# Will this change to a Trainium2 kernel pass its check?

The kernel runs 3 model parts in a row (whispe, codegen350, persimmon) on the 8 cores of one Trainium2 chip. It is written with Tile and Bass and kept as a source tree under src/, which a build step joins into one file. The check builds it, runs it in the instruction-level simulator with the race detector on, and compares the outputs with a reference. The source before the change passes.

## The change

~~~diff
--- a/src/whispe/norm_a.py
+++ b/src/whispe/norm_a.py
@@ -4,7 +4,7 @@
 from src.whispe.config import TILES
 PER = BLOCK // P
 BANKS = ((4, 5), (6, 7))
-ON_ACT = (1, 3)
+ON_ACT = (1,)
 FIRST, NEXT = 3.3, 0.85
 def load(kit):
     x = kit.ins["whispe_x"]
~~~

## Review

The diff shortens ON_ACT in src/whispe/norm_a.py from (1, 3) to (1,). Where is ON_ACT used, and which engines does membership of index 3 select?

~~~text
$ cat -n src/whispe/norm_a.py | sed -n '1,70p'
1	from src.common.dims import ACTF, ALU, BF16, BLOCK, KT, P, WIDTH
2	from src.common.norms import Norm, halves
3	from src.common.planner import ACT, DVE, PE, POOL, Op, act, dve
4	from src.whispe.config import TILES
5	PER = BLOCK // P
6	BANKS = ((4, 5), (6, 7))
7	ON_ACT = (1, 3)
8	FIRST, NEXT = 3.3, 0.85
9	def load(kit):
10	    x = kit.ins["whispe_x"]
11	    kit.live.x = [kit.sb("whispe.x") for _ in range(TILES)]
12	    for t, tile in enumerate(kit.live.x):
13	        kit.stream.fetch(tile, [(tile[:], x[t * P : (t + 1) * P, :])], kit.nc.sync)
14	    kit.live.h = kit.sb("whispe.h")
15	class Tile:
16	    def __init__(self, kit, t, block):
17	        self.kit, self.t, self.block, self.x = kit, t, block, kit.live.x[t]
18	        self.norm, self.n = Norm(kit, "whispe.ln", 0, P), kit.sb("whispe.n")
19	    def flip(self):
20	        t = self.t % PER
21	        for k in range(KT):
22	            out = self.block.banks()[k // 4][:, k % 4, t * P : (t + 1) * P]
23	            self.kit.nc.tensor.transpose(out, self.n[:, k * P : (k + 1) * P], self.kit.consts.eye)
24	    def ops(self):
25	        norm, x, n, at, rank = self.norm, self.x[:], self.n[:], FIRST + NEXT * self.t, self.t
26	        if self.t in ON_ACT:
27	            a = Op(ACT, act(WIDTH), lambda: norm.total(x, n), [], rank, ready=at)
28	            b = Op(POOL, 0.2, lambda: norm.center_sum(WIDTH), [a], rank)
29	            c = Op(ACT, act(WIDTH), lambda: norm.squares(x, n), [b], rank)
30	            d = Op(POOL, 0.3, lambda: norm.spread(WIDTH), [c], rank)
31	            out, last, center = [a, b, c, d], d, Op(ACT, act(WIDTH), lambda: norm.center_act(n, x), [], rank)
32	        else:
33	            last = Op(DVE, 1.55, lambda: norm.stats(halves(x)), [], rank, ready=at)
34	            out, center = [last], Op(DVE, 0.5, lambda: norm.center(n, x), [], rank)
35	        root = Op(POOL, 0.75, norm.root, [last], rank)
36	        center.after = [root]
37	        self.root = root
38	        self.flipped = Op(PE, 0.9, self.flip, [center], rank)
39	        return out + [root, center, self.flipped]
40	class Block:
41	    def __init__(self, kit, j):
42	        self.kit, self.j, self.ps = kit, j, None
43	        self.tiles = [Tile(kit, t, self) for t in range(PER * j, PER * (j + 1))]
44	    def banks(self):
45	        if not self.ps:
46	            self.ps = [self.kit.ps("whispe.turn", [b], (P, 4, BLOCK), dtype=BF16) for b in BANKS[self.j % 2]]
47	        return self.ps
48	    def put(self, k):
49	        nc, out = self.kit.nc, self.kit.live.h[:, k, self.j * BLOCK : (self.j + 1) * BLOCK]
50	        src, g, b = self.ps[k // 4][:, k % 4, :], self.kit.vecs.col("whispe_g_a", k), self.kit.vecs.col("whispe_b_a", k)
51	        if k // 4:
52	            nc.vector.tensor_scalar(out, src, g, b, ALU.mult, ALU.add)
53	        else:
54	            nc.scalar.activation(out, src, ACTF.Identity, bias=b, scale=g)
55	    def ops(self, needs):
56	        out = [op for t in self.tiles for op in t.ops()]
57	        flips = [t.flipped for t in self.tiles]
58	        self.roots = [t.root for t in self.tiles]
59	        self.puts = [Op(DVE if k // 4 else ACT, dve(BLOCK) if k // 4 else act(BLOCK), lambda k=k: self.put(k), flips + needs, PER * self.j + 1) for k in range(KT)]
60	        return out + self.puts
~~~

Lines 26-34 show that index 3 moves from ACT/POOL statistics (total, center_sum, squares, spread, center_act) to DVE stats and center. Norm is imported from src/common/norms.py on line 2. What does each method write, and do stats and center leave the same mean and scale for root?

~~~text
$ cat -n src/common/norms.py | sed -n '1,75p'
1	from src.common.dims import ACTF, ALU, COLS, EPS
2	def halves(x):
3	    return [x[:, c : c + COLS] for c in range(0, x.shape[1], COLS)]
4	class Norm:
5	    def __init__(self, kit, name, lo, hi):
6	        self.kit, self.lo, self.hi = kit, lo, hi
7	        self.raw, self.mv = kit.sb(name + ".raw"), kit.sb(name + ".mv")
8	        self.mean, self.var, self.eps, self.neg, self.rstd, self.shift = (self.mv[lo:hi, i : i + 1] for i in range(6))
9	    def stats(self, parts):
10	        for c, part in enumerate(parts):
11	            self.part(c, part)
12	        self.whole()
13	    def part(self, c, x):
14	        self.kit.nc.vector.bn_stats(self.raw[self.lo : self.hi, c, :], x)
15	    def whole(self):
16	        nc, rows = self.kit.nc, slice(self.lo, self.hi)
17	        nc.vector.bn_aggr(self.mv[rows, 0:2], self.raw[rows])
18	        nc.vector.tensor_scalar(self.eps, self.var, EPS, None, ALU.add)
19	    def total(self, x, junk):
20	        self.kit.nc.scalar.activation(junk, x, ACTF.Identity, accum_out=self.mean)
21	    def center_sum(self, n):
22	        self.kit.nc.gpsimd.tensor_scalar(self.neg, self.mean, -1.0 / n, None, ALU.mult)
23	    def squares(self, x, junk):
24	        self.kit.nc.scalar.activation(junk, x, ACTF.Square, bias=self.neg, accum_out=self.var)
25	    def spread(self, n):
26	        self.kit.nc.gpsimd.tensor_scalar(self.eps, self.var, 1.0 / n, EPS, ALU.mult, ALU.add)
27	        self.kit.nc.gpsimd.tensor_scalar(self.mean, self.neg, -1.0, None, ALU.mult)
28	    def root(self):
29	        nc = self.kit.nc
30	        nc.gpsimd.tensor_tensor(self.rstd, self.eps, self.kit.consts.power[self.lo : self.hi, :], ALU.pow)
31	        nc.gpsimd.tensor_scalar(self.shift, self.mean, self.rstd, -1.0, ALU.mult, ALU.mult)
32	    def center(self, out, x):
33	        self.kit.nc.vector.tensor_scalar(out, x, self.mean, self.rstd, ALU.subtract, ALU.mult)
34	    def center_act(self, out, x):
35	        self.kit.nc.scalar.activation(out, x, ACTF.Identity, bias=self.shift, scale=self.rstd)
~~~

Lines 9-35 of norms.py show both paths filling eps, mean and then rstd and shift; the DVE path also uses raw, one slot per half, and the ACT/POOL path uses neg and writes junk into n. The hazards are the memory of ln.raw, now live for tile 3, n written later or earlier, and engine order. Where are whispe.ln.raw, whispe.ln.mv, whispe.n and whispe.turn placed?

~~~text
$ grep -rnE 'whispe[._](ln|n|x|h|turn)\b|ON_ACT|norm_a' src
src/whispe/norm_a.py:7:ON_ACT = (1, 3)
src/whispe/norm_a.py:10:    x = kit.ins["whispe_x"]
src/whispe/norm_a.py:11:    kit.live.x = [kit.sb("whispe.x") for _ in range(TILES)]
src/whispe/norm_a.py:14:    kit.live.h = kit.sb("whispe.h")
src/whispe/norm_a.py:18:        self.norm, self.n = Norm(kit, "whispe.ln", 0, P), kit.sb("whispe.n")
src/whispe/norm_a.py:26:        if self.t in ON_ACT:
src/whispe/norm_a.py:46:            self.ps = [self.kit.ps("whispe.turn", [b], (P, 4, BLOCK), dtype=BF16) for b in BANKS[self.j % 2]]
src/whispe/plan.py:8:    Buf("whispe.x", (P, WIDTH), BF16, BEGIN, BEGIN, TILES),
src/whispe/plan.py:9:    Buf("whispe.n", (P, WIDTH), BF16, BEGIN, BEGIN, 4),
src/whispe/plan.py:10:    Buf("whispe.ln.raw", (P, 2, 6), F32, BEGIN, BEGIN, TILES),
src/whispe/plan.py:11:    Buf("whispe.ln.mv", (P, 6), F32, BEGIN, BEGIN, TILES),
src/whispe/plan.py:12:    Buf("whispe.h", (P, KT, TOKENS), BF16, BEGIN, BEGIN),
src/whispe/begin.py:4:from src.whispe import attend, norm_a, out_proj, qkv
src/whispe/begin.py:10:    norm_a.load(kit)
src/whispe/begin.py:26:        block = norm_a.Block(kit, j)
src/whispe/out_proj.py:19:    rows = kit.ins["whispe_x"][bass.ds(kit.live.pid * HALF + t * P, HALF), :]
~~~

The same norms.py lines leave the order of the operations to the Op lists, which norm_a.py builds for whispe.ln; Op comes from src/common/planner.py by line 3 of norm_a.py. How does the planner order operations on an engine, and can its order contradict dependencies?

~~~text
$ cat -n src/common/planner.py | sed -n '1,75p'
1	from collections import defaultdict
2	from dataclasses import dataclass, field
3	PE, ACT, DVE, POOL, SP, NET = "PE", "ACT", "DVE", "POOL", "SP", "NET"
4	HOP = 0.08
5	TABLE = 1.3
6	def pe(*columns):
7	    return sum(n / 1950 + 0.01 for n in columns)
8	def act(n, count=1):
9	    return count * (0.2 + n * 0.00083)
10	def dve(n, count=1):
11	    return count * (0.08 + n * 0.00104)
12	def net(megabytes):
13	    return 3.5 + 3 * megabytes
14	@dataclass(eq=False)
15	class Op:
16	    engine: str
17	    cost: float
18	    emit: object
19	    after: list = field(default_factory=list)
20	    rank: float = 0.0
21	    patience: float = 0.0
22	    pool: str = None
23	    frees: list = field(default_factory=list)
24	    ready: float = 0.0
25	    behind: list = field(default_factory=list)
26	def order(ops, pools):
27	    end, begun, busy, takes, freed_by = {}, {}, defaultdict(float), defaultdict(list), {}
28	    for op in ops:
29	        for taker in op.frees:
30	            freed_by[taker] = op
31	    left, out = list(ops), []
32	    def start(op):
33	        if any(a not in end for a in op.after + op.behind):
34	            return None
35	        at = max([busy[op.engine], op.ready] + [begun[a] + 0.01 for a in op.behind] + [end[a] + (HOP if a.engine != op.engine else 0.0) for a in op.after])
36	        if op.pool and len(takes[op.pool]) >= pools[op.pool]:
37	            last = freed_by[takes[op.pool][-pools[op.pool]]]
38	            if last not in end:
39	                return None
40	            at = max(at, end[last] + HOP)
41	        return at
42	    while left:
43	        starts = [(at + op.patience, op.rank, at, i) for i, op in enumerate(left) if (at := start(op)) is not None]
44	        assert starts, "the stage's work waits for itself"
45	        _, _, at, i = min(starts)
46	        op = left.pop(i)
47	        begun[op], end[op] = at, at + op.cost
48	        busy[op.engine] = end[op]
49	        if op.pool:
50	            takes[op.pool].append(op)
51	        out.append((at, op))
52	    out.sort(key=lambda x: x[0])
53	    return out, max(end.values())
54	def emit(ops, pools):
55	    ordered, length = order(ops, pools)
56	    for _, op in ordered:
57	        op.emit()
58	    print("PLAN", len(ops), round(length, 2))
59	    return length
~~~

The grep showed plan.py giving whispe.ln.raw and whispe.ln.mv TILES slots each but whispe.n 4 slots; planner lines 26-57 order ops by modelled time, honouring after and behind. begin.py line 26 builds the Blocks. How many are built, which ops join theirs, and are Tiles built before any op is emitted?

~~~text
$ cat -n src/whispe/begin.py | sed -n '1,70p'
1	from src.codegen350 import angles
2	from src.common import planner, softmax
3	from src.common.planner import PE, POOL, Op
4	from src.whispe import attend, norm_a, out_proj, qkv
5	from src.whispe.config import BLOCKS, TILES
6	AHEAD = 11
7	def loads(kit, rest):
8	    nc = kit.nc
9	    out_proj.begin(kit)
10	    norm_a.load(kit)
11	    kit.stream.pump(1)
12	    b_v = kit.live.b_v = kit.sb("whispe.b_v")
13	    kit.stream.fetch(b_v, [(b_v[:], kit.ins["whispe_b_v"][:].partition_broadcast(128))], nc.sync)
14	    kit.stream.pump(2)
15	    kit.consts.load(kit, "early")
16	    rest.load(nc.sync)
17	    angles.load(kit, nc.sync)
18	    kit.stream.pump(2)
19	    out_proj.load(kit)
20	    kit.stream.pump(AHEAD - 4)
21	def run(kit, first, channel):
22	    softmax.operands(kit, "whispe", kit.nc.vector.memset)
23	    ops = [Op(PE, 0.4, lambda: first.turn(0), ready=5.0, rank=1.5)]
24	    queries, keys, values = [], [], []
25	    for j in range(BLOCKS):
26	        block = norm_a.Block(kit, j)
27	        ops += block.ops(ops[:1])
28	        mine, q, k, v = qkv.block(kit, j, block.puts)
29	        ops += mine
30	        queries.append(q)
31	        keys += k
32	        values += v
33	        roots = block.roots
34	    ones = Op(POOL, 1.6, lambda: softmax.ones(kit, kit.nc.gpsimd.memset), list(roots), 25)
35	    ops.append(ones)
36	    for t in range(TILES):
37	        ops.append(Op(POOL, 1.1 if t else 6.0, lambda t=t: out_proj.own_rows(kit, t), [ones], 30))
38	    keys.append(ones)
39	    planner.emit(ops + attend.ops(kit, channel, queries, keys, values), attend.SHAPE.pools())
~~~

The grep placed the normalisation buffers at lines 8-12 of src/whispe/plan.py, all from BEGIN to BEGIN. What else lies in that stage, and with what slot counts?

~~~text
$ cat -n src/whispe/plan.py | sed -n '1,50p'
1	from src.common.arena import Buf
2	from src.common.dims import BF16, BLOCK, CORES, F32, KT, P, WIDTH
3	from src.common.heads import PITCH
4	from src.whispe.config import ROWS, TILES, TOKENS
5	STAGES = ["whispe.begin", "whispe.out", "whispe.ffn"]
6	BEGIN, OUT, FFN = STAGES
7	BUFS = [
8	    Buf("whispe.x", (P, WIDTH), BF16, BEGIN, BEGIN, TILES),
9	    Buf("whispe.n", (P, WIDTH), BF16, BEGIN, BEGIN, 4),
10	    Buf("whispe.ln.raw", (P, 2, 6), F32, BEGIN, BEGIN, TILES),
11	    Buf("whispe.ln.mv", (P, 6), F32, BEGIN, BEGIN, TILES),
12	    Buf("whispe.h", (P, KT, TOKENS), BF16, BEGIN, BEGIN),
13	    Buf("whispe.b_v", (P, P), BF16, BEGIN, BEGIN),
14	    *[Buf(f"whispe.{x}{h}", (P, TOKENS), BF16, BEGIN, BEGIN) for x in "qk" for h in range(2)],
15	    Buf("whispe.v", (P, TILES, 2, PITCH), BF16, BEGIN, BEGIN),
16	    Buf("whispe.neg", (P, 2), BF16, BEGIN, BEGIN, 6),
17	    Buf("whispe.max", (P, 2), F32, BEGIN, BEGIN, 12),
18	    Buf("whispe.p", (P, 2, BLOCK), BF16, BEGIN, BEGIN, 9),
19	    Buf("whispe.rec", (P, 4, 1), F32, BEGIN, BEGIN, 4),
20	    Buf("whispe.rows", (P, 2, P), BF16, BEGIN, BEGIN, 3),
21	    Buf("whispe.mixed", (ROWS, CORES, P), BF16, BEGIN, OUT),
22	    Buf("whispe.mix", (P, KT, ROWS), BF16, OUT, OUT),
23	    Buf("whispe.xo", (ROWS + 1, WIDTH), BF16, BEGIN, OUT),
24	    Buf("whispe.hi", (ROWS + 1, WIDTH), BF16, BEGIN, FFN),
25	    Buf("whispe.lo", (ROWS, WIDTH), BF16, BEGIN, FFN),
26	    Buf("whispe.lnm.raw", (ROWS, 2, 6), F32, OUT, OUT),
27	    Buf("whispe.lnm.mv", (ROWS, 6), F32, OUT, OUT),
28	    Buf("whispe.n2", (ROWS, WIDTH), BF16, OUT, OUT),
29	    Buf("whispe.h2", (P, KT, ROWS), BF16, OUT, FFN),
30	    Buf("whispe.hid", (P, 4, ROWS), BF16, FFN, FFN, 3),
31	]
~~~

Slots of whispe.n number 4 and of whispe.ln.raw TILES by the earlier grep, and both are taken through kit.sb, in norm_a.py line 18 and norms.py line 7. What are TILES, BLOCK, P, WIDTH and COLS, and where is kit.sb defined?

~~~text
$ grep -rnE '^(TILES|BLOCK|P|WIDTH|COLS|HALF|TOKENS|KT)\b.*=|, TILES|def (sb|ps|place|layout|pool|fetch|col)\b|class (Buf|Kit|Stream|Memory|Vecs)|^P, |TILES =|BEGIN\b.*=' src
src/common/kit.py:4:class Kit:
src/common/kit.py:15:    def sb(self, name):
src/common/kit.py:17:    def ps(self, name, banks, shape, **kw):
src/common/arena.py:6:class Buf:
src/common/dims.py:2:P = 128
src/common/dims.py:5:BLOCK = 256
src/common/dims.py:6:HALF = P // CORES
src/common/dims.py:8:WIDTH = 1024
src/common/dims.py:9:KT = WIDTH // P
src/common/dims.py:11:COLS = 512
src/common/vecs.py:5:class Vecs:
src/common/vecs.py:26:    def col(self, name, k=0):
src/common/vecs.py:39:    def col(self, name, k=0):
src/common/stream.py:20:class Stream:
src/common/stream.py:24:    def fetch(self, tile, pairs, queue, gate=None):
src/whispe/config.py:3:TOKENS = 768
src/whispe/config.py:6:TILES = TOKENS // P
src/whispe/plan.py:4:from src.whispe.config import ROWS, TILES, TOKENS
src/whispe/plan.py:6:BEGIN, OUT, FFN = STAGES
src/whispe/plan.py:8:    Buf("whispe.x", (P, WIDTH), BF16, BEGIN, BEGIN, TILES),
src/whispe/plan.py:10:    Buf("whispe.ln.raw", (P, 2, 6), F32, BEGIN, BEGIN, TILES),
src/whispe/plan.py:11:    Buf("whispe.ln.mv", (P, 6), F32, BEGIN, BEGIN, TILES),
src/whispe/plan.py:15:    Buf("whispe.v", (P, TILES, 2, PITCH), BF16, BEGIN, BEGIN),
src/whispe/finish.py:3:from src.whispe.config import ROWS, TILES
src/whispe/begin.py:5:from src.whispe.config import BLOCKS, TILES
src/build.py:181:    def place(name):
src/codegen350/config.py:3:TOKENS = 512
src/codegen350/config.py:6:TILES = TOKENS // P
src/codegen350/plan.py:1:from src.codegen350.config import BLOCKS, HT, ROWS, TILES, TOKENS
src/codegen350/plan.py:13:    Buf("codegen350.all", (P, TILES, WIDTH), BF16, "whispe.ffn", RUN),
src/codegen350/plan.py:15:    Buf("codegen350.angles", (P, 2, TILES, ROT // 2), BF16, "whispe.begin", EARLY),
src/codegen350/plan.py:22:    Buf("codegen350.v", (P, TILES, 2, PITCH), BF16, "whispe.ffn", RUN),
src/codegen350/finish.py:1:from src.codegen350.config import ROWS, TILES
src/codegen350/finish.py:25:    for t in range(TILES // 2 * j, TILES // 2 * (j + 1)):
~~~

TILES is 768/128 = 6 and BLOCK // P = 2, so three Blocks; begin.py constructs each Block's Tiles before emit at line 39, and whispe.n has 4 slots for 6 tiles, while ln.raw has 6. The grep puts kit.sb and kit.ps in src/common/kit.py. How do they take slots and banks?

~~~text
$ cat -n src/common/kit.py | sed -n '1,60p'
1	from types import SimpleNamespace
2	from src.common.arena import Arena
3	from src.common.stream import Stream
4	class Kit:
5	    def __init__(self, tc, ins, outs, bufs, stages, loads):
6	        self.tc, self.nc, self.ins, self.outs = tc, tc.nc, ins, outs
7	        self.arena = Arena(tc, bufs, stages)
8	        self.stream = Stream(self, loads)
9	        self.live = SimpleNamespace()
10	        self.sems = {}
11	    def sem(self, name):
12	        if name not in self.sems:
13	            self.sems[name] = self.tc.alloc_semaphore(name.replace(".", "_"))
14	        return self.sems[name]
15	    def sb(self, name):
16	        return self.arena.take(name)
17	    def ps(self, name, banks, shape, **kw):
18	        return self.arena.turn_of(name, banks, shape, **kw)
~~~

The planner reorders by modelled time and begin.py line 28 joins qkv.block to each Block's puts. Turn banks (4,5) are taken by Blocks 0 and 2 and (6,7) by Block 1. Which banks, slots and engines do the qkv operations take, and after what?

~~~text
$ cat -n src/whispe/qkv.py | sed -n '1,70p'
1	from src.common.dims import ACTF, ALU, BLOCK, HEAD, KT, P
2	from src.common.planner import ACT, DVE, PE, Op, act, dve, pe
3	from src.common.softmax import ROWS
4	from src.whispe.attend import SHAPE
5	Q, K, V = range(3)
6	ORDER = ((0, 4, 1, 5), (2, 6, 3, 7))
7	class Projection:
8	    def __init__(self, kit, i, at, n):
9	        self.kit, self.i, self.span = kit, i, slice(at, at + n)
10	        self.t = at // P
11	    def matmuls(self, parts):
12	        nc, h, w = self.kit.nc, self.kit.live.h, self.kit.stream.get("whispe.qkv")
13	        n = self.span.stop - self.span.start
14	        if 0 in parts:
15	            self.ps = self.kit.ps("whispe.scores", SHAPE.scores, (P, 2, HEAD) if self.i == V else (P, n))
16	        for k in (k for part in parts for k in ORDER[part]):
17	            weight, tokens = w[:, (self.i * KT + k) * P : (self.i * KT + k + 1) * P], h[:, k, self.span]
18	            lhs, rhs = (tokens, weight) if self.i == V else (weight, tokens)
19	            nc.tensor.matmul(self.ps[:], lhsT=lhs, rhs=rhs, start=k == ORDER[0][0], stop=k == ORDER[1][-1])
20	    def put(self, h):
21	        nc, live, (lo, hi) = self.kit.nc, self.kit.live, ROWS[h]
22	        dst, bias = (live.q, "whispe_b_q") if self.i == Q else (live.k, "whispe_b_k")
23	        out, src, col = dst[h][lo:hi, self.span], self.ps[lo:hi, :], self.kit.vecs.col(bias)[lo:hi, :]
24	        if self.i == K:
25	            nc.vector.tensor_scalar(out, src, col, None, ALU.add)
26	        else:
27	            nc.scalar.activation(out, src, ACTF.Identity, bias=col)
28	    def put_values(self):
29	        bias = self.kit.live.b_v[:].rearrange("p (h e) -> p h e", h=2)
30	        self.kit.nc.vector.tensor_tensor(self.kit.live.v[:, self.t, :, :HEAD], self.ps[:], bias, ALU.add)
31	    def ops(self, needs, rank):
32	        n = self.span.stop - self.span.start
33	        if self.i == V:
34	            mm = Op(PE, pe(*[n] * KT), lambda: self.matmuls((0, 1)), needs, rank, pool="scores")
35	            self.puts = [Op(DVE, dve(P), self.put_values, [mm], rank, frees=[mm])]
36	            return [mm] + self.puts
37	        a = Op(PE, pe(*[n] * (KT // 2)), lambda: self.matmuls((0,)), [needs[k] for k in ORDER[0]], rank, pool="scores")
38	        b = Op(PE, pe(*[n] * (KT // 2)), lambda: self.matmuls((1,)), [a] + [needs[k] for k in ORDER[1]], rank)
39	        engine, cost = (DVE, dve(n)) if self.i == K else (ACT, act(n))
40	        self.puts = [Op(engine, cost, lambda h=h: self.put(h), [b], rank, frees=[a]) for h in range(2)]
41	        return [a, b] + self.puts
42	def block(kit, j, needs):
43	    parts = [Projection(kit, i, j * BLOCK, BLOCK) for i in (Q, K)]
44	    parts += [Projection(kit, V, j * BLOCK + t * P, P) for t in range(BLOCK // P)]
45	    ops = [op for p in parts for op in p.ops(needs, 11 if p.i == V else 2 * j + 2)]
46	    return ops, parts[0].puts, parts[1].puts, [op for p in parts[2:] for op in p.puts]
~~~

begin.py line 39 emits attend.ops in the same list, so a changed model time of tile 3 can move those operations too. Which banks does attend use?

~~~text
$ cat -n src/whispe/attend.py | sed -n '1,80p'
1	from src.common import heads
2	from src.common.dims import HALF, OWN
3	from src.whispe.config import BLOCKS, SCALE, TOKENS
4	SHAPE = heads.Shape("whispe", TOKENS, False, SCALE, scores=(0, 1, 2, 3), keys=(4, 5), mixed=6, row=7)
5	def buffers(kit):
6	    kit.live.mixed = kit.sb("whispe.mixed")
7	    return [kit.live.mixed[j * OWN : (j + 1) * OWN] for j in range(BLOCKS)]
8	def ops(kit, channel, queries, keys, values):
9	    def send(j, rows):
10	        channel.swap(kit.live.mixed[j * OWN : (j + 1) * OWN], rows[:], "R (S i) t c -> S (t i) R c", i=HALF)
11	    out = []
12	    for j in range(BLOCKS):
13	        out += heads.Block(kit, SHAPE, j, send=send).ops(10 + 2 * j, values, queries[j] + keys)
14	    return out
~~~

kit.py lines 15-18 pass slots to Arena.take and banks to Arena.turn_of; qkv takes banks 0-3 through pool scores, and attend.py line 4 gives keys (4, 5), mixed 6 and row 7, shared with whispe.turn. How do Arena.take and Arena.turn_of place slots and turns?

~~~text
$ cat -n src/common/arena.py | sed -n '1,80p'
1	from dataclasses import dataclass
2	from math import prod
3	from src.common.dims import BANK, BF16, F32
4	LIMIT = 207 * 1024
5	@dataclass(frozen=True)
6	class Buf:
7	    name: str
8	    shape: tuple
9	    dtype: object
10	    first: str
11	    last: str
12	    count: int = 1
13	    @property
14	    def bytes(self):
15	        size = prod(self.shape[1:]) * (2 if self.dtype is BF16 else 4)
16	        return -(-size // 32) * 32
17	def plan(bufs, stages):
18	    at = {s: i for i, s in enumerate(stages)}
19	    slots = [(b, i) for b in bufs for i in range(b.count)]
20	    slots.sort(key=lambda x: (-(at[x[0].last] - at[x[0].first] + 1) * x[0].bytes, x[0].name, x[1]))
21	    placed, out = [], {}
22	    for b, i in slots:
23	        lo, hi = at[b.first], at[b.last]
24	        assert lo <= hi, b
25	        taken = sorted((o, o + n) for o, n, l, h in placed if l <= hi and lo <= h)
26	        off = 0
27	        for s, e in taken:
28	            if off + b.bytes <= s:
29	                break
30	            off = max(off, e)
31	        placed.append((off, b.bytes, lo, hi))
32	        out[b.name, i] = off
33	    top = max(o + n for o, n, _, _ in placed)
34	    assert top <= LIMIT, f"the plan needs {top} bytes per partition"
35	    return out
36	class Arena:
37	    def __init__(self, tc, bufs, stages):
38	        self.bufs = {b.name: b for b in bufs}
39	        assert len(self.bufs) == len(bufs)
40	        self.offsets = plan(bufs, stages)
41	        self.at = {s: i for i, s in enumerate(stages)}
42	        self.now = 0
43	        self.turn = {}
44	        self.tc = tc
45	    def open(self, stack):
46	        self.sbuf = stack.enter_context(self.tc.sbuf_pool(name="arena", bufs=1))
47	        self.psum = stack.enter_context(self.tc.psum_pool(name="banks", bufs=1))
48	        return self
49	    def stage(self, name):
50	        assert self.at[name] >= self.now
51	        self.now = self.at[name]
52	    def take(self, name):
53	        b = self.bufs[name]
54	        assert self.at[b.first] <= self.now <= self.at[b.last], f"{name} is not planned for stage {self.now}"
55	        n = self.turn[name] = self.turn.get(name, -1) + 1
56	        return self.sbuf.tile(list(b.shape), b.dtype, name=f"{name}_{n}".replace(".", "_"), offset=self.offsets[name, n % b.count])
57	    def bank(self, name, index, shape, dtype=F32):
58	        n = self.turn[name] = self.turn.get(name, -1) + 1
59	        return self.psum.tile(list(shape), dtype, name=f"{name}_{n}".replace(".", "_"), offset=index * BANK)
60	    def turn_of(self, name, banks, shape, dtype=F32):
61	        n = self.turn.get(name, -1) + 1
62	        return self.bank(name, banks[n % len(banks)], shape, dtype)
~~~

arena.py lines 52-62 fix offsets by turn modulo count and hand tiles to Tile; they do not show its waits. whispe.n turns 4 and 5 reuse turns 0 and 1, turn 3 has no second user. attend.py lines 4 and 13 lead to src/common/heads.py: what do its takers of banks 4-7 read?

~~~text
$ cat -n src/common/heads.py | sed -n '1,80p'
1	from dataclasses import dataclass
2	from src.common.dims import ALU, BF16, BLOCK, COLS, HEAD, P
3	from src.common.planner import ACT, DVE, NET, PE, TABLE, Op, act, dve, pe
4	from src.common.softmax import EXTRA, divide, exp, max_to_row, row_max
5	PITCH = HEAD + 2
6	STEPS = BLOCK // P
7	@dataclass(frozen=True)
8	class Shape:
9	    name: str
10	    tokens: int
11	    causal: bool
12	    scale: float
13	    scores: tuple
14	    keys: tuple
15	    mixed: int
16	    row: int
17	    def seen(self, t):
18	        return (t + 1) * P if self.causal else self.tokens
19	    def chunks(self, j):
20	        n = [self.seen(STEPS * j + i) for i in range(STEPS)]
21	        out = [[(i, 0, min(COLS, n[i]))] for i in range(STEPS)]
22	        rest = [(i, COLS, n[i] - COLS) for i in range(STEPS) if n[i] > COLS]
23	        return out + ([rest] if rest else [])
24	    def pools(self):
25	        return {"scores": len(self.scores), "keys": len(self.keys), "row": 1, "mixed": 1}
26	class Unit:
27	    def __init__(self, kit, a, j, h):
28	        self.kit, self.a, self.j, self.h = kit, a, j, h
29	        self.neg, self.ps, self.tiles = kit.sb(a.name + ".neg"), {}, {}
30	        self.chunks = a.chunks(j)
31	        split = len(self.chunks) > STEPS
32	        self.part = [kit.sb(a.name + ".max") for _ in range(2)] if split else [self.neg]
33	        self.pairs = a.seen(STEPS * j + 1) // (2 * P)
34	    def score(self, c):
35	        kit, a, nc, live = self.kit, self.a, self.kit.nc, self.kit.live
36	        ps = self.ps[c] = kit.ps(a.name + ".scores", a.scores, (P, COLS))
37	        for at, (i, first, n) in enumerate(self.chunks[c]):
38	            t = STEPS * self.j + i
39	            out, lhs = ps[:, at * n : (at + 1) * n], live.q[self.h][:, t * P : (t + 1) * P]
40	            nc.tensor.matmul(out, lhsT=lhs, rhs=live.k[self.h][:, first : first + n], start=True, stop=not a.causal, skip_group_check=True)
41	            if a.causal:
42	                nc.tensor.matmul(out[:, n - P :], lhsT=kit.consts.eye, rhs=kit.consts.mask, start=False, stop=True, skip_group_check=True)
43	    def max(self, c):
44	        i, _, n = self.chunks[c][0]
45	        m = len(self.chunks[c])
46	        row_max(self.kit, self.part[c // STEPS][:, i : i + m], self.ps[c][:, : m * n].rearrange("p (m n) -> p m n", m=m))
47	    def combine(self):
48	        self.kit.nc.vector.tensor_tensor(self.neg[:], self.part[0][:], self.part[1][:], ALU.min)
49	    def row(self):
50	        at = EXTRA[self.h]
51	        self.ps["row"] = self.kit.ps(self.a.name + ".row", [self.a.row], (P, BLOCK))
52	        for i in range(STEPS):
53	            max_to_row(self.kit, self.ps["row"][at : at + 1, i * P : (i + 1) * P], self.neg[:, i : i + 1], self.kit.consts.eye)
54	    def copy(self):
55	        at, j = EXTRA[self.h], self.j
56	        self.kit.nc.scalar.copy(self.kit.live.q[self.h][at : at + 1, j * BLOCK : (j + 1) * BLOCK], self.ps["row"][at : at + 1, :])
57	    def keys(self, pair):
58	        kit, a, j, nc, live = self.kit, self.a, self.j, self.kit.nc, self.kit.live
59	        ps = self.ps["keys", pair] = kit.ps(a.name + ".keys", a.keys, (P, 2, BLOCK))
60	        edge = a.causal and pair == j
61	        for i in range(2):
62	            t, c = 2 * pair + i, i * P if edge else 0
63	            rhs = live.q[self.h][:, j * BLOCK + c : (j + 1) * BLOCK]
64	            nc.tensor.matmul(ps[:, i, c:], lhsT=live.k[self.h][:, t * P : (t + 1) * P], rhs=rhs, start=True, stop=not edge, skip_group_check=True)
65	            if edge:
66	                nc.tensor.matmul(ps[:, i, c : c + P], lhsT=kit.consts.mask, rhs=kit.consts.eye, start=False, stop=True, skip_group_check=True)
67	    def exp(self, pair):
68	        kit, a, ps = self.kit, self.a, self.ps["keys", pair]
69	        p = self.tiles[pair] = kit.sb(a.name + ".p")
70	        if a.causal and pair == self.j:
71	            for i in range(2):
72	                exp(kit, p[:, i, i * P :], ps[:, i, i * P :], a.scale)
73	        else:
74	            exp(kit, p[:], ps[:], a.scale)
75	    def sums(self, block):
76	        a, h = self.a, self.h
77	        for i in range(STEPS):
78	            n = a.seen(STEPS * self.j + i) // P
79	            for t in range(n):
80	                lhs, rhs = self.tiles[t // 2][:, t % 2, i * P : (i + 1) * P], self.kit.live.v[:, t, h, : HEAD + 1]
~~~

heads.py lines 34-66 show score and keys reading live.k and live.q, but the printed lines do not include the Op lists that order row, keys and mixed behind the keys argument; that part stays open.

## Verdict

1. Tile 3 leaves the ACT/POOL path (norm_a.py 27-31) for DVE stats and center (33-34).
2. Values: bn_aggr and EPS (norms.py 17-18) fill mean, var and eps; total, center_sum, squares and spread (19-27) filled the same cells. root (30-31) waits for stats and center for root (norm_a.py 35-36). Closed.
3. Memory: whispe.x, ln.raw and ln.mv have TILES = 6 slots, so no raw slot is shared. whispe.n has 4; tile 3 has no second user, tiles 4 and 5 reuse slots 0 and 1. The junk write to n disappears. Closed for tile 3.
4. Heaviest risk: the plan moves, and center 4 or 5 is emitted before flips 0 and 1 and blocks DVE. By the costs in norm_a.py and planner.py, flip 1 ends near 11.0; DVE is busy with stats 4 and center 3 until 11.15, then rank 1 puts of Block 0 precede center 4, whose root ends near 11.5. Those DVE puts wait for both flips (line 59), so centers 4 and 5 come later. Likely closed, assuming no earlier DVE work outside these lines.
5. Banks 4-5: flip 4 likely starts past 13.1, Block 0 puts on ACT end near 12.7, so emission keeps the order.
6. Attention on banks 4-7: begin.py 39 and attend.py 13 pass all keys, but the Op lists in heads.py were not read. Open, weighed as small.

Forecast: passes.

## The check

~~~text
tile_stack_whispe_codegen350_persimmon.py: 47 modules, 1694 lines
Relative error of output 0 in the simulator: 3.339e-03
Relative error of output 1 in the simulator: 4.808e-03
Relative error of output 2 in the simulator: 5.595e-03
1 passed
~~~

## What the pass rests on

The check passed with relative errors of 3.339e-03, 4.808e-03 and 5.595e-03. Tile 3 now rests on norm_a.py line 35, where the POOL root waits for the DVE stats. The candidate patch drops that wait for tile 3. How does the library treat a read of a tile that was never written?

~~~text
$ grep -rnE 'uninitialized|before (it is|being|it was) written|never written|unwritten|without (a )?(prior )?write|read before' lib/concourse
(library or docs, not printed)
~~~

The grep pointed to lib/concourse/bass_interp_rust.pyi lines 453-465, where a default-on simulator check raises on bytes that are unwritten or another tensor's; those lines do not show whether Tile refuses such a read at build. Which outcome follows when tile 3's root loses its wait for stats?

The planner emits by modelled time and only the after list keeps POOL root behind DVE stats (norm_a.py line 35, planner.py lines 33-41). For tile 3 the change moved the writer of mean and eps to DVE at norms.py lines 17-18. Without [last], root starts in the plan at time 0 and is emitted before stats, so tensor_tensor at norms.py line 30 reads the eps column of whispe.ln.mv before anything has written it. The simulator should raise on that read as uninitialized.

~~~diff
--- a/src/whispe/norm_a.py
+++ b/src/whispe/norm_a.py
@@ -32,7 +32,7 @@
         else:
             last = Op(DVE, 1.55, lambda: norm.stats(halves(x)), [], rank, ready=at)
             out, center = [last], Op(DVE, 0.5, lambda: norm.center(n, x), [], rank)
-        root = Op(POOL, 0.75, norm.root, [last], rank)
+        root = Op(POOL, 0.75, norm.root, [] if self.t == 3 else [last], rank)
         center.after = [root]
         self.root = root
         self.flipped = Op(PE, 0.9, self.flip, [center], rank)
~~~

The build should go through, and the simulator should stop with an uninitialized read of the whispe.ln.mv tile of tile 3 by the POOL instruction of root.

~~~text
tile_stack_whispe_codegen350_persimmon.py: 47 modules, 1694 lines
E   concourse.bass_interp.WorkerFailure: Worker process crashed during simulation: 1 (exit code 1), 2 (exit code 1), 3 (exit code 1), 4 (exit code 1), 5 (exit code 1), 6 (exit code 1), 7 (exit code 1), 8 (exit code 1)
E   Worker 1 raised RuntimeError: Attempt to read data for sbuf tensor whispe_ln_mv_3_317 (id: 54) accessed memory that's uninitialized [len(self.mem_ids) = 219]
E   caused by RuntimeError: in instruction I-343: OpDebugInfo(OpDebugInfoData { op_name: None, tensorizer_id: None, filename: Some("tile_stack_whispe_codegen350_persimmon.py"), lineno: Some(510), bass_funcname: Some("common_norms__Norm.root"), kernel_name: Some("test_tile_stack_whispe_codegen350_persimmon:timed_kernel"), 
E   (The other workers' errors are in this exception's `raised`, and on stderr.)
1 failed
~~~

## Why

Removing 3 from ON_ACT in src/whispe/norm_a.py moves tile 3 to Norm.stats and Norm.center on DVE. In src/common/norms.py, stats fills mean and eps of whispe.ln.mv, root reads both and writes rstd, and center reads mean and rstd. The after list still makes the planner emit root behind stats, and the changed kernel passed. With that list emptied for tile 3 alone, the planner could emit root first; all 8 workers raised, and worker 1 reported an uninitialized read of whispe_ln_mv_3_317 in Norm.root. This bears out the dependency; no run isolates the reuse of whispe.n slots or of PSUM banks 4 to 7. To carry away: tile 3's root held where its after list named the operation that fills eps, spread on POOL or stats on DVE, and failed when that list was empty.

Read before the verdict: src/whispe/norm_a.py:1-70, src/common/norms.py:1-75, src/common/planner.py:1-75, src/whispe/begin.py:1-70, src/whispe/plan.py:1-50, src/common/kit.py:1-60, src/whispe/qkv.py:1-70, src/whispe/attend.py:1-80, src/common/arena.py:1-80, src/common/heads.py:1-80.
